# Will this change to a Trainium2 kernel pass its check?

The kernel runs 3 model parts in a row (persimmon, moonl, qwen317) on the 8 cores of one Trainium2 chip. It is written with Tile and Bass and kept as a source tree under src/, which a build step joins into one file. The check builds it, runs it in the instruction-level simulator with the race detector on, and compares the outputs with a reference. The source before the change passes.

## The change

~~~diff
--- a/src/common/attend.py
+++ b/src/common/attend.py
@@ -35,9 +35,11 @@
     def tiles(self, tiles, send):
         units = [Unit(t, h) for t in tiles for h in range(self.view.heads)]
         n = len(units)
-        last = self.view.maximum_last
+        last, filled = self.view.maximum_last, None
         for i in range(-2, n + 1):
-            filled = self.fillers.pop(0)(self.fill_banks.next()) if self.fillers and i >= FIRST_FILLER else None
+            copy, filled = filled, None
+            if self.fillers and i >= FIRST_FILLER:
+                filled = self.fillers.pop(0)(self.fill_banks.next())
             if i + 2 < n:
                 self.scores(units[i + 2])
             if 0 <= i + 1 < n and not last:
@@ -49,11 +51,13 @@
                 self.mix(units[i - 1])
             if 0 <= i + 1 < n and last:
                 self.soften(units[i + 1])
+            if copy:
+                copy()
             if self.chunks:
                 done.append(self.output(self.out_banks))
             if i >= 1 and units[i - 1].head == self.view.heads - 1:
                 self.collect(units[i - 1], send())
-            if filled:
+            if filled and i == n:
                 filled()
             yield done[-1] if done else None
         while self.chunks:
--- a/src/ending.py
+++ b/src/ending.py
@@ -34,7 +34,7 @@
         qwen317_plan.load_weights(job, [arrived])
     with job.section():
         gate_up.blocks(0, range(1, 3))
-        normed = middle.norm_rows(job, middle.sum_rows(job, 2, sum_banks))
+        normed = middle.norm_rows(job, middle.sum_rows(job, 2, m.ring(4, 5, 6, 7)))
         gated = gate_up.blocks(0, range(3, HIDDEN_BLOCKS))
         job.result([m.group0], [gated])
         gated = gate_up.blocks(1, range(HIDDEN_BLOCKS))
--- a/src/moonl/project.py
+++ b/src/moonl/project.py
@@ -82,21 +82,25 @@
         self.note("qr", half, self.turned)
         return full
     def arrange(self, half):
-        job, m, dve, tiles = self.job, self.job.mem, self.job.dve, HALVES[half]
+        job, m, tiles, marks = self.job, self.job.mem, HALVES[half], []
         latent, part = getattr(m, f"latent{half}"), slice(tiles[0], tiles[-1] + 1)
         job.touch(m.krT, m.latp)
         by_tile = lambda ap: ap.rearrange("p t (r i) -> p r t i", r=8)
         for k in range(LATENT_BLOCKS + 1):
             dst = m.latp[:, k, part, :] if k < LATENT_BLOCKS else m.krT[:, part, :]
-            moved = dve.tensor_copy(by_tile(dst), latent[:, :, k, :].rearrange("p r (t i) -> p r t i", i=16))
-        self.moved = job.V.tick(moved)
-        self.note("kr", half, self.moved)
-        job.result([latent], [self.moved])
+            src = latent[:, :, k, :].rearrange("p r (t i) -> p r t i", i=16)
+            if k % 2:
+                marks.append(job.A.tick(job.act.activation(by_tile(dst), src, Act.Copy)))
+            else:
+                marks.append(job.V.tick(job.dve.tensor_copy(by_tile(dst), src)))
+        self.moved = marks[:LATENT_BLOCKS]
+        self.note("kr", half, marks[-1])
+        job.result([latent], marks[-2:])
     def keys_values(self, half):
         job, m, pe, dve, act, tiles = self.job, self.job.mem, self.job.pe, self.job.dve, self.job.act, HALVES[half]
         part, width = slice(tiles[0], tiles[-1] + 1), 128 * len(tiles)
         job.touch(m.wlift, m.knT, m.v2, m.latp)
-        hold(pe, job.wlift_mark, self.moved)
+        hold(pe, job.wlift_mark, *self.moved)
         source = lambda k: m.latp[:, k, part, :].rearrange("p t c -> p (t c)")
         for h in range(HEADS):
             bank, full = self.columns(half, lambda k: m.wlift[:, k, 256 * h : 256 * h + PLAIN], LATENT_BLOCKS, source)
~~~

## Review

The change moves filler copies one round later in attend.py, swaps the bank ring of sum_rows in ending.py, and splits arrange between two engines in project.py. What order do the lines of attend.py set between fillers, chunks, output and collect in each round, and how are fill_banks drawn?

~~~text
$ cat -n src/common/attend.py | sed -n '1,80p'
1	from concourse import mybir
2	from src.common.arena import BF16, F32
3	from src.common.order import Ring, Slot, hold
4	Op, Act = mybir.AluOpType, mybir.ActivationFunctionType
5	AX = mybir.AxisListType
6	FIRST_FILLER = 5
7	def place(mem, prefix, at, phases):
8	    for i in range(2):
9	        mem.place(f"{prefix}probs{i}", (128, 768), BF16, at + 1536 * i, phases)
10	        mem.place(f"{prefix}probsT{i}", (128, 768), BF16, at + 3072 + 1536 * i, phases)
11	        mem.place(f"{prefix}mixT{i}", (128, 256), BF16, at + 6144 + 512 * i, phases)
12	    mem.place(f"{prefix}soft_room", (128, 8), F32, at + 7168, phases)
13	def advance(steps, n):
14	    for _ in range(n):
15	        assert next(steps) is None
16	def finish(steps):
17	    while (done := next(steps)) is None:
18	        pass
19	    return done
20	class Unit:
21	    def __init__(self, tile, head):
22	        self.tile, self.head, self.keys = tile, head, 128 * (tile + 1)
23	class Attention:
24	    def __init__(self, job, view):
25	        m = job.mem
26	        self.job, self.view = job, view
27	        self.score_banks = Ring([m.banks[0:2], m.banks[2:4]])
28	        self.flip_banks, self.mix_bank = m.ring(4, 5), m.banks[6]
29	        self.out_banks, self.late_banks, self.fill_banks = m.ring(7), m.ring(7, 0, 1, 2, 3), m.ring(1, 3)
30	        pair = lambda name: Ring([Slot(getattr(m, f"{view.prefix}{name}{i}")) for i in range(2)])
31	        self.probs, self.flips, self.mixes = pair("probs"), pair("probsT"), pair("mixT")
32	        self.room = getattr(m, f"{view.prefix}soft_room")
33	        self.rooms = Ring([self.room[:, 2 * i : 2 * i + 2] for i in range(4)])
34	        self.chunks, self.copies, self.fillers = [], [], []
35	    def tiles(self, tiles, send):
36	        units = [Unit(t, h) for t in tiles for h in range(self.view.heads)]
37	        n = len(units)
38	        last = self.view.maximum_last
39	        for i in range(-2, n + 1):
40	            filled = self.fillers.pop(0)(self.fill_banks.next()) if self.fillers and i >= FIRST_FILLER else None
41	            if i + 2 < n:
42	                self.scores(units[i + 2])
43	            if 0 <= i + 1 < n and not last:
44	                self.soften(units[i + 1])
45	            done = [self.output(self.out_banks)] if len(self.chunks) > 1 and self.view.chunks_a_step > 1 else []
46	            if 0 <= i < n:
47	                self.flip(units[i])
48	            if i >= 1:
49	                self.mix(units[i - 1])
50	            if 0 <= i + 1 < n and last:
51	                self.soften(units[i + 1])
52	            if self.chunks:
53	                done.append(self.output(self.out_banks))
54	            if i >= 1 and units[i - 1].head == self.view.heads - 1:
55	                self.collect(units[i - 1], send())
56	            if filled:
57	                filled()
58	            yield done[-1] if done else None
59	        while self.chunks:
60	            yield self.output(self.late_banks)
61	    def scores(self, u):
62	        job, pe = self.job, self.job.pe
63	        banks = self.score_banks.next()
64	        u.pair, u.banks = banks[0].pair, banks if u.keys > 512 else banks[:1]
65	        job.touch(u.pair, job.mem.table16, *self.view.operands[0])
66	        hold(pe, *(b.free for b in u.banks), *self.view.score_marks(u.tile))
67	        for start in range(0, u.keys, 512):
68	            stop = min(start + 512, u.keys)
69	            terms = self.view.score_terms(u.head, u.tile, slice(start, stop))
70	            for j, (q, k) in enumerate(terms):
71	                ends = stop < u.keys and j == len(terms) - 1
72	                pe.matmul(u.pair[:, start:stop], q, k, start=j == 0, stop=ends)
73	        u.scored = job.P.tick(pe.matmul(u.pair[:, u.keys - 128 : u.keys], job.ident, job.causal, start=False, stop=True))
74	    def soften(self, u):
75	        job = self.job
76	        u.probs, room = self.probs.next(), self.rooms.next()
77	        top, u.total = room[:, 0:1], room[:, 1:2]
78	        job.touch(u.pair, self.room, u.probs.t)
79	        u.p, s = u.probs.t[:, : u.keys], u.pair[:, : u.keys]
80	        hold(job.dve, u.scored)
~~~

The lines of attend.py read so far did not show who reads the marks of arrange. Which lines of src name moved, krT, latp, latent, or the class that owns arrange?

~~~text
$ grep -rnE '\.moved|krT|latp|latent[0-9{]|arrange\(half|\.arrange|Projection|LATENT_BLOCKS =|\"latent|fillers|fill_banks|FIRST_FILLER' src
src/ending.py:7:def fillers(job):
src/handover.py:34:    projection = project.Projection(job)
src/handover.py:40:    x.gather(m.latent0[:], lat[:])
src/handover.py:54:    x.gather(m.latent1[:], lat[:])
src/handover.py:63:        projection.arrange(0)
src/handover.py:74:        projection.arrange(1)
src/moonl/config.py:3:LATENT, LATENT_BLOCKS = 384, 3
src/moonl/project.py:31:class Projection:
src/moonl/project.py:36:        self.turned = self.moved = None
src/moonl/project.py:86:        latent, part = getattr(m, f"latent{half}"), slice(tiles[0], tiles[-1] + 1)
src/moonl/project.py:87:        job.touch(m.krT, m.latp)
src/moonl/project.py:90:            dst = m.latp[:, k, part, :] if k < LATENT_BLOCKS else m.krT[:, part, :]
src/moonl/project.py:92:        self.moved = job.V.tick(moved)
src/moonl/project.py:93:        self.note("kr", half, self.moved)
src/moonl/project.py:94:        job.result([latent], [self.moved])
src/moonl/project.py:98:        job.touch(m.wlift, m.knT, m.v2, m.latp)
src/moonl/project.py:99:        hold(pe, job.wlift_mark, self.moved)
src/moonl/project.py:100:        source = lambda k: m.latp[:, k, part, :].rearrange("p t c -> p (t c)")
src/moonl/project.py:113:                last = pe.matmul(bank.f32[:, :256], m.latp[:, k, t, :], values[:, k, :, PLAIN:], start=k == 0, stop=k == LATENT_BLOCKS - 1)
src/moonl/plan.py:22:    put("latent0", (128, 8, 4, 48), BF16, 39936, (5, 7))
src/moonl/plan.py:23:    put("latent1", (128, 8, 4, 32), BF16, 43008, (5, 7))
src/moonl/plan.py:25:    put("krT", (128, 5, 128), BF16, 47616, (7, 8))
src/moonl/plan.py:55:    put("latp", (128, 3, 5, 128), BF16, 173056, (7, 7))
src/moonl/attention.py:11:        self.operands = [m.qnT, m.knT, m.qrz, m.krT], [m.v2], [m.wo2]
src/moonl/attention.py:20:        return [plain, (m.qrz[:, head, tile, :], flat(m.krT[:])[:, keys])]
src/schedule.py:13:    buffers = [m.gathered0, m.gathered1, m.gathered2, m.tokens0, m.tokens1, m.latent0, m.latent1, m.partials3]
src/schedule.py:27:            units.fillers = ending.fillers(job)
src/schedule.py:29:            ending.run(job, units.read, units.fillers)
src/common/attend.py:6:FIRST_FILLER = 5
src/common/attend.py:29:        self.out_banks, self.late_banks, self.fill_banks = m.ring(7), m.ring(7, 0, 1, 2, 3), m.ring(1, 3)
src/common/attend.py:34:        self.chunks, self.copies, self.fillers = [], [], []
src/common/attend.py:40:            filled = self.fillers.pop(0)(self.fill_banks.next()) if self.fillers and i >= FIRST_FILLER else None
src/persimmon/opening.py:51:        marks = norm_in.arrange(self.job)
src/persimmon/opening.py:86:        self.arrange()
~~~

The grep shows arrange called at handover.py lines 63 and 74, and fillers built in ending.py and attached at schedule.py line 27. Old self.moved is read at project.py lines 93, 94 and 99: in the note for kr, in the result for latent and in the hold of PE. Open hazards: ScalarE reading latent without a wait; PSUM banks 1 and 3 kept open while score rounds use them. What do handover.py lines show about who waits before arrange?

~~~text
$ cat -n src/handover.py | sed -n '1,80p'
1	from src.common.attend import advance
2	from src.moonl import attention, enter, project
3	from src.moonl.config import HALVES, ORDER, WIDTH, rows
4	from src.persimmon import mlp, tail
5	from src.qwen317 import plan as qwen317_plan
6	def norm_entry(job, half):
7	    m = job.mem
8	    job.tail_marks[half] = tail.rows_out(job, HALVES[half], m.ring(6, 7))[-1:]
9	    own = getattr(m, f"rows{half}")[:, :WIDTH]
10	    return enter.norm(job, slice(0, rows(half)), own, job.tail_marks[half], m.entry_normed)
11	def first_half(job, banks):
12	    m, x = job.mem, job.exchange
13	    for t in range(5):
14	        out = job.send_rows()
15	        with job.section():
16	            if t == 3:
17	                project.widen_angles(job)
18	                attention.silence_copy(job)
19	            wait = job.up_ready, *job.wdn_marks
20	            if t == 4:
21	                copies, _ = mlp.down(job, t, out, banks, wait, range(2))
22	                normed = norm_entry(job, 0)
23	                copies += mlp.down(job, t, out, banks, wait, range(2, 4))[0]
24	            else:
25	                copies, _ = mlp.down(job, t, out, banks, wait)
26	            job.result([out], copies)
27	        x.scatter(getattr(m, f"recv{t}")[:], out[:])
28	    with job.section():
29	        own, flipped = enter.flip(job, 0, m.entry_normed, normed, "moonl_g_a", m.banks[4:6])
30	    x.gather(m.tokens0[:], own[:])
31	    return own, flipped
32	def second_half(job, banks, own, flipped):
33	    m, x, out = job.mem, job.exchange, job.send_rows()
34	    projection = project.Projection(job)
35	    with job.section():
36	        ready = enter.latent(job, 0, own, flipped, m.banks[6])
37	        first, _ = mlp.down(job, 5, out, banks, (), range(2))
38	        lat = enter.flip_latent(job, 0, ready, m.banks[7])
39	        job.touch(out)
40	    x.gather(m.latent0[:], lat[:])
41	    with job.section():
42	        normed = norm_entry(job, 1)
43	        rest, lowered = mlp.down(job, 5, out, banks, (), range(2, 4))
44	        job.result([out], [*first, *rest])
45	        own, flipped = enter.flip(job, 1, m.entry_normed, normed, "moonl_g_a", m.banks[4:6])
46	    x.gather(m.tokens1[:], own[:])
47	    x.scatter(m.recv5[:], out[:])
48	    with job.section():
49	        project.turn_tables(job, m.banks[4], [lowered])
50	        ready = enter.latent(job, 1, own, flipped, m.banks[6])
51	        asked = projection.queries(0)
52	        job.result([m.tokens0], [asked])
53	        lat = enter.flip_latent(job, 1, ready, m.banks[7])
54	    x.gather(m.latent1[:], lat[:])
55	    return projection
56	def down_and_entry(job):
57	    m, x, banks = job.mem, job.exchange, job.mem.ring(0, 1, 2, 3)
58	    job.tail_marks, job.normed2_read, job.latn_read = [None, None], None, None
59	    projection = second_half(job, banks, *first_half(job, banks))
60	    units = attention.begin(job, projection.marks)
61	    steps = units.tiles(ORDER, job.send_rows)
62	    with job.section():
63	        projection.arrange(0)
64	        projection.keys_values(0)
65	        advance(steps, 2)
66	        tail.rows_out(job, (5,), m.ring(4, 5, 7))
67	    pages = tail.pages(job)
68	    x.to_first(pages)
69	    with job.section():
70	        advance(steps, 2)
71	        projection.banks, projection.swap_banks = m.ring(0, 1, 7), m.ring(4)
72	        asked = projection.queries(1)
73	        job.result([m.tokens1], [asked])
74	        projection.arrange(1)
75	        full = projection.keys_values(1)
76	        qwen317_plan.load_small(job, [asked])
77	        qwen317_plan.load_keys(job, [full])
78	        qwen317_plan.load_output(job, [full])
79	    with job.tc.If(job.rank < 1):
80	        x.store(job.outs[0], pages, range(len(pages)))
~~~

The grep pointed at ending.py line 7 for the builder of fillers. Which function builds each filler, and which banks do sum_banks hold in contrast with ring 4 to 7?

~~~text
$ cat -n src/ending.py | sed -n '1,75p'
1	from src.common.warm import keep
2	from src.moonl import middle, mlp, tail
3	from src.moonl import plan as moonl_plan
4	from src.moonl.config import HIDDEN_BLOCKS, WIDTH
5	from src.qwen317 import attend, enter, finish, prepare, project
6	from src.qwen317 import plan as qwen317_plan
7	def fillers(job):
8	    job.key_marks = [None] * 8
9	    return [lambda bank, pair=pair: prepare.flip_keys(job, pair, bank) for pair in range(8)]
10	def run(job, attended, left):
11	    m, x = job.mem, job.exchange
12	    banks, sum_banks, flip_bank = m.ring(0, 1, 2, 3), m.ring(6, 7), m.banks[4]
13	    gate_up = mlp.GateUp(job)
14	    def down(*tiles):
15	        for t in tiles:
16	            out = job.send_rows()
17	            with job.section():
18	                copies, _ = mlp.down(job, t, out, banks, gate_up.ready)
19	                job.result([out], copies)
20	            if t == 4:
21	                x.stack_rows(m.recv5[:, :WIDTH], out[112:128, :WIDTH])
22	            x.scatter(getattr(m, f"recv{t}")[:, :WIDTH], out[:, :WIDTH])
23	    with job.section():
24	        normed = middle.norm_rows(job, middle.sum_rows(job, 1, sum_banks))
25	        for i, fill in enumerate(left):
26	            fill(m.banks[2 + i % 2])()
27	        keep(job, m.banks[7], 10)
28	        arrived = gate_up.blocks(0, range(1))
29	        own = middle.flip(job, 1, normed, m.banks[4:6])
30	        middle.split_tokens(job, normed)
31	    x.gather(m.group1[:], own[:])
32	    with job.section():
33	        moonl_plan.load_down(job, [arrived])
34	        qwen317_plan.load_weights(job, [arrived])
35	    with job.section():
36	        gate_up.blocks(0, range(1, 3))
37	        normed = middle.norm_rows(job, middle.sum_rows(job, 2, sum_banks))
38	        gated = gate_up.blocks(0, range(3, HIDDEN_BLOCKS))
39	        job.result([m.group0], [gated])
40	        gated = gate_up.blocks(1, range(HIDDEN_BLOCKS))
41	        job.result([m.group1], [gated])
42	        own = middle.flip(job, 2, normed, m.banks[4:6])
43	        enter.selections(job)
44	        prepare.tables(job)
45	    x.gather(m.group2[:], own[:])
46	    x.stack_rows(m.splits[:].rearrange("p j n -> p (j n)"), m.split_rows[16:32].rearrange("p j n -> p (j n)"))
47	    down(4, 0, 1)
48	    with job.section():
49	        gated = gate_up.blocks(2, range(HIDDEN_BLOCKS))
50	        job.result([m.group2], [gated])
51	        copies = enter.pick(job, m.recv5, m.splits, banks)
52	        qwen317_plan.load_values(job, [gated])
53	    down(2)
54	    with job.section():
55	        prepare.clear(job, [attended])
56	        enter.flip(job, copies, flip_bank)
57	        job.act.preload_act_table_set("natural_log_exp_and_others")
58	        enter.measure(job, copies)
59	        read = project.project(job, m.banks[5])
60	    down(3)
61	    with job.section():
62	        finish.clear(job, [read])
63	        scored = attend.scores(job, m.banks[6], flip_bank)
64	        softened = attend.soften(job, m.banks[6], scored)
65	        tail.rows_out(job, 0, banks)
66	        attend.flip_weights(job, flip_bank, softened)
67	        tail.rows_out(job, 1, banks)
68	    tiles, pages = tail.pages(job, (0, 1))
69	    x.to_first(pages)
70	    with job.tc.If(job.rank < 1):
71	        x.store(job.outs[1], pages, tiles)
72	    with job.section():
73	        mixed = attend.values(job, m.banks[7], flip_bank)
74	        tail.rows_out(job, 2, banks, slice(0, 1))
75	        finish.product(job, mixed, m.banks[5])
~~~

The lines showed fillers drawing banks 1 and 3 and score pairs 0:2 and 2:4, where a unit over 512 keys takes both banks; the filler function is prepare.flip_keys. What does flip_keys write, what do its holds wait on, and when is bank.free set?

~~~text
$ cat -n src/qwen317/prepare.py | sed -n '1,41p'
1	from concourse import mybir
2	from src.common.order import hold
3	from src.qwen317.config import SCALE
4	Op = mybir.AluOpType
5	def flip_keys(job, pair, bank):
6	    m, pe = job.mem, job.pe
7	    job.touch(m.kcache, m.table16, bank.pair)
8	    hold(pe, bank.free, job.kcache_marks[pair // 2])
9	    for i in range(8):
10	        src = m.kcache[:, 2 * pair + i // 4, 128 * (i % 4) : 128 * (i % 4) + 128]
11	        last = pe.transpose(bank.b16[:, 128 * i : 128 * i + 128], src, job.ident)
12	    full = job.P.tick(last)
13	    dst = m.kcache[:, 2 * pair : 2 * pair + 2, :].rearrange("p b k -> p (b k)")
14	    def copy():
15	        hold(job.act if pair % 2 else job.dve, full)
16	        if pair % 2:
17	            bank.free = job.A.tick(job.act.activation(dst, bank.b16, mybir.ActivationFunctionType.Copy))
18	        else:
19	            bank.free = job.V.tick(job.dve.tensor_copy(dst, bank.b16))
20	        job.key_marks[pair] = bank.free
21	    return copy
22	def tables(job):
23	    m, pool, G = job.mem, job.pool, job.G
24	    job.touch(m.gain3, m.angles3, m.turn3, m.pick, m.place3)
25	    hold(pool, *job.small3_marks)
26	    pool.tensor_copy(m.place3[:], m.pick[:, 2:])
27	    for j, scale in ((0, SCALE), (1, 1.0)):
28	        for part, sign in ((0, -scale), (1, scale)):
29	            to, other = slice(64 * part, 64 * part + 64), slice(64 - 64 * part, 128 - 64 * part)
30	            a, b = m.turn3[:, 0, j, to], m.turn3[:, 1, j, to]
31	            pool.tensor_tensor(a, m.gain3[:, j, to], m.angles3[:, 0, :], Op.mult)
32	            last = G.tick(pool.tensor_tensor(b, m.gain3[:, j, other], m.angles3[:, 1, :], Op.mult))
33	            hold(pool, last)
34	            pool.tensor_scalar(a, a, scale, None, Op.mult)
35	            job.turn3_ready = G.tick(pool.tensor_scalar(b, b, sign, None, Op.mult))
36	def clear(job, after):
37	    m, pool = job.mem, job.pool
38	    job.touch(m.spread_q, m.spread_p)
39	    hold(pool, *after)
40	    pool.memset(m.spread_q[:], 0.0)
41	    job.cleared = job.G.tick(pool.memset(m.spread_p[:], 0.0))
~~~

The earlier lines named ORDER and HALVES from moonl/config.py without values. Which order of tiles decides when a unit of more than 512 keys takes bank 1 or 3?

~~~text
$ cat -n src/moonl/config.py | sed -n '1,12p'
1	TOKENS, TILES, WIDTH, BLOCKS = 640, 5, 1536, 12
2	HEADS, PLAIN, TURNED, VALUE = 2, 128, 64, 128
3	LATENT, LATENT_BLOCKS = 384, 3
4	HIDDEN_BLOCKS = 4
5	HALVES = ((0, 1, 2), (3, 4))
6	ORDER = (0, 1, 4, 3, 2)
7	GROUPS = ((0, 1), (4,), (3, 2))
8	HIDDEN_PLACES = {0: 0, 1: 1, 3: 2, 2: 3, 4: 4}
9	EPS = 1e-6
10	SCALE = 0.093819419
11	def rows(half):
12	    return 16 * len(HALVES[half])
~~~

handover.py and ending.py call job.section and job.result, and flip_keys calls job.touch and ticks. What do these do in job.py, including waits for section inputs on each engine?

~~~text
$ cat -n src/common/job.py | sed -n '1,42p'
1	from contextlib import contextmanager
2	from src.common.arena import Arena
3	from src.common.exchange import Exchange
4	from src.common.order import Clock, hold
5	from src.common.stream import Stream
6	class Job:
7	    def __init__(self, tc, ins, outs):
8	        self.tc, self.nc, self.ins, self.outs = tc, tc.nc, ins, outs
9	        nc = tc.nc
10	        self.pe, self.dve, self.act, self.pool, self.sp = nc.tensor, nc.vector, nc.scalar, nc.gpsimd, nc.sync
11	        self.P, self.V, self.A, self.G = (Clock(tc, f"{n}_count") for n in ("pe", "dve", "act", "pool"))
12	        self.mem = Arena(nc)
13	        self.early, self.late = tc.alloc_semaphore("section_open"), tc.alloc_semaphore("section_result")
14	        self.stream = Stream(self, depth=12)
15	        self.exchange = Exchange(self)
16	        self.rank_on_act, self._rank = self.act.partition_id(), None
17	        self.done, self.results, self.sends = None, [], 0
18	    @property
19	    def rank(self):
20	        if self._rank is None:
21	            self._rank = self.sp.partition_id()
22	        return self._rank
23	    @contextmanager
24	    def section(self):
25	        self.done, self.results = {(self.early, 1): [], (self.late, 1): []}, []
26	        with self.tc.tile_critical(done=self.done):
27	            self.pe.nop().then_inc(self.early, 1)
28	            yield
29	            hold(self.pool, *self.results)
30	            self.pool.nop().then_inc(self.late, 1)
31	        self.done = None
32	    def send_rows(self):
33	        self.sends = self.sends % 3 + 1
34	        return getattr(self.mem, f"send{self.sends - 1}")
35	    def touch(self, *tensors):
36	        listed = self.done[self.early, 1]
37	        for t in tensors:
38	            if all(t.name != x.name for x in listed):
39	                listed.append(t[:])
40	    def result(self, tensors, marks):
41	        self.done[self.late, 1] += [t[:] for t in tensors]
42	        self.results += marks
~~~

The ending.py change gives middle.sum_rows a ring of banks 4 to 7 at line 37. How do sum_rows, norm_rows and flip in moonl/middle.py pass on banks and waits?

~~~text
$ cat -n src/moonl/middle.py | sed -n '1,52p'
1	from concourse import mybir
2	from src.common.flip import flip_rows
3	from src.common.fold import fold
4	from src.common.norms import inverse_root
5	from src.common.order import hold
6	from src.common.tables import column
7	from src.moonl import enter
8	from src.moonl.config import BLOCKS, EPS, WIDTH
9	Op, Act = mybir.AluOpType, mybir.ActivationFunctionType
10	PIECES = (((0, (0, 1), slice(0, 32)),), ((1, (1,), slice(0, 32)),), ((1, (0,), slice(0, 16)), (0, (2,), slice(32, 48))))
11	FLIPPED = ((32, slice(None)), (32, slice(1, 2)), (48, slice(0, 3, 2)))
12	def sum_rows(job, group, banks):
13	    m, summed = job.mem, []
14	    for half, tiles, part in PIECES[group]:
15	        x, res = getattr(m, f"rows{half}"), getattr(m, f"res2{half}")
16	        received = [getattr(m, f"recv{3 * half + j}") for j in tiles]
17	        job.touch(x, res)
18	        hold(job.dve, *job.tail_marks[half])
19	        places = [(j, r[:, :WIDTH]) for j, r in zip(tiles, received)]
20	        marks, read = fold(job, places, part.stop, range(WIDTH // 512), banks, x, res, None, part.start)
21	        job.result(received, [read])
22	        if group == 2:
23	            square = enter.mean_square(job, part, res, marks)
24	        else:
25	            measured = enter.measure(job, part, res, marks, m.middle_normed)
26	        summed.append((part, res))
27	    if group == 2:
28	        job.act.preload_act_table_set("natural_log_exp_and_others")
29	        both = m.room3[:48, :]
30	        measured = inverse_root(job, both[:, 1:2], both[:, 0:1], 1.0, EPS, square)
31	    return [(*each, measured) for each in summed]
32	def norm_rows(job, summed):
33	    job.touch(*(res for _, res, _ in summed))
34	    return [enter.scale(job, part, res, measured, job.mem.middle_normed) for part, res, measured in summed]
35	def flip(job, group, normed, banks):
36	    m, (rows, keep) = job.mem, FLIPPED[group]
37	    out = getattr(m, f"owngroup{group}")
38	    job.touch(m.middle_normed, m.vec_cols)
39	    block = lambda k: m.middle_normed[:rows, 128 * k : 128 * k + 128]
40	    gain = lambda k: column(job, "moonl_g_m", k)
41	    marks, job.normed2_read = flip_rows(job, block, rows, BLOCKS, banks, out, gain, None, normed, keep)
42	    job.result([out], marks)
43	    return out
44	def split_tokens(job, summed):
45	    m, act, dve = job.mem, job.act, job.dve
46	    job.touch(m.res21)
47	    hold(act, *summed)
48	    high = job.A.tick(act.activation(m.split_rows[:, 0, :], m.res21[:], Act.Copy))
49	    hold(dve, high)
50	    low = job.V.tick(dve.tensor_tensor(m.split_rows[:, 1, :], m.res21[:], m.split_rows[:, 0, :], Op.subtract))
51	    job.tail_marks[1] = [*job.tail_marks[1], low]
52	    job.result([m.split_rows], [low])
~~~

The moonl view given to Attention decides value marks and heads; attention.py line 20 showed krT in score terms. What do its score_marks and maximum_last say about waits on kr?

~~~text
$ cat -n src/moonl/attention.py | sed -n '1,36p'
1	from concourse import mybir
2	from src.common.attend import Attention
3	from src.common.order import hold
4	from src.moonl.config import HEADS, VALUE
5	class View:
6	    prefix, heads, chunks, chunks_a_step = "m_", HEADS, 3, 2
7	    dve_copies = maximum_last = True
8	    def __init__(self, job, marks):
9	        self.job, self.mem, self.marks = job, job.mem, marks
10	        m = job.mem
11	        self.operands = [m.qnT, m.knT, m.qrz, m.krT], [m.v2], [m.wo2]
12	        self.out_marks = (job.wo2_ready,)
13	    def score_marks(self, tile):
14	        upto = slice(0, tile + 1)
15	        return [self.marks["qn"][tile], self.marks["qr"][tile], self.job.qr_cleared, *self.marks["kn"][upto], *self.marks["kr"][upto]]
16	    def score_terms(self, head, tile, keys):
17	        m = self.mem
18	        flat = lambda t: t.rearrange("p t i -> p (t i)")
19	        plain = (m.qnT[:, head, tile, :], flat(m.knT[:, head])[:, keys])
20	        return [plain, (m.qrz[:, head, tile, :], flat(m.krT[:])[:, keys])]
21	    def value_marks(self, tile):
22	        return self.marks["v"][: tile + 1]
23	    def values(self, head, block):
24	        return self.mem.v2[:, block, VALUE * head : VALUE * head + VALUE]
25	    def mix_place(self, head):
26	        return slice(0, 128), slice(128 * head, 128 * head + 128)
27	    def out_weights(self, block, cut):
28	        return self.mem.wo2[:, block, cut]
29	def silence_copy(job):
30	    m = job.mem
31	    job.touch(m.wo2, m.odd_flag)
32	    hold(job.pool, job.wo2_mark, job.flag_mark)
33	    rows = m.wo2[:, 0, :]
34	    job.wo2_ready = job.G.tick(job.pool.tensor_scalar(rows, rows, m.odd_flag[:], None, mybir.AluOpType.mult))
35	def begin(job, marks):
36	    return Attention(job, View(job, marks))
~~~

The lines show arrange holding nothing before it reads latent. Whether ScalarE is stopped at section entry for the gathered latent depends on tile_critical. Where in the library is tile_critical defined, and which engines does it stop?

~~~text
$ grep -rnE 'def tile_critical|critical.*engine|engine.*critical' lib/concourse
(library or docs, not printed)
~~~

The sum_rows body passes its bank ring to fold in common/fold.py. How does fold draw banks, hold their free marks and order its accumulation, so that four banks instead of two can be judged?

~~~text
$ cat -n src/common/fold.py | sed -n '1,26p'
1	from concourse import mybir
2	from src.common.order import hold
3	from src.common.tables import adder
4	Op, Act = mybir.AluOpType, mybir.ActivationFunctionType
5	def fold(job, received, rows, chunks, banks, base, out, bias=None, first_row=0, by_act=None):
6	    pe, dve, marks, part = job.pe, job.dve, [], slice(first_row, rows)
7	    job.touch(job.mem.table16)
8	    for n in chunks:
9	        bank, cut = banks.next(), slice(512 * n, 512 * n + 512)
10	        job.touch(bank.pair)
11	        hold(pe, bank.free)
12	        if bias:
13	            pe.matmul(bank.f32[:rows, :], bias[0][:, :rows], bias[1][:, cut], start=True, stop=False)
14	        if by_act:
15	            pe.matmul(bank.f32[:rows, :], by_act[0], by_act[1][:, cut], start=not bias, stop=False)
16	        for at, (j, tile) in enumerate(received):
17	            first, ends = not (bias or by_act) and at == 0, at == len(received) - 1
18	            last = pe.matmul(bank.f32[:rows, :], adder(job, j, rows), tile[:, cut], start=first, stop=ends)
19	        full = job.P.tick(last)
20	        hold(job.act if by_act else dve, full)
21	        if by_act:
22	            bank.free = job.A.tick(job.act.activation(out[part, cut], bank.f32[part, :], Act.Copy))
23	        else:
24	            bank.free = job.V.tick(dve.tensor_tensor(out[part, cut], bank.f32[part, :], base[part, cut], Op.add))
25	        marks.append(bank.free)
26	    return marks, full
~~~

The fold lines hold and set bank.free, and the units give scores of tile 4 before round 5. The tile_critical definition was found at tile_rust.pyi line 849. What does its description say about engines that wait at entry and about tensors missing from the done lists?

~~~text
$ cat -n lib/concourse/tile_rust.pyi | sed -n '845,915p'
(library or docs, not printed)
~~~

Does the changed kernel pass the check?

## Verdict

1. Fillers: attend.py now copies one round later. Rounds 5 to 10 alternate banks 1 and 3; each copy sets bank.free (prepare.py 15-20) before that bank's next fill holds it. Tile 4 scores both banks in rounds 2 and 3, before round 5; later units have at most 512 keys and use the lower bank. Round 10 copies both, so six fillers run as before and two remain.
2. arrange: blocks 0 and 2 run on DVE, 1 and krT on ScalarE. The matmuls hold the marks of all three latp blocks, score_marks reads the kr mark, and the latent result holds the last mark of each engine. Tile makes ScalarE wait for the gathered latent.
3. sum_rows: fold holds and sets bank.free on each bank of the ring.

Forecast: passes.

## The check

~~~text
tile_stack_persimmon_moonl_qwen317.py: 43 modules, 2241 lines
Relative error of output 0 in the simulator: 3.856e-03
Relative error of output 1 in the simulator: 5.331e-03
Relative error of output 2 in the simulator: 5.058e-03
1 passed
~~~

## What the pass rests on

The check passed, so the drains possibly kept for round 10 did not fail it. The choice falls on the hold in keys_values of project.py, which now waits on marks of two engines. Does the kernel fail when PE holds the DVE mark of block 2 but not the ScalarE mark of block 1?

In project.py the hold of keys_values carries the marks of all three latp blocks. Blocks 0 and 2 are copied by DVE and block 1 by ScalarE. With the mark of block 2 alone, which also covers block 0 on the same DVE clock, PE can read block 1 of latp without any wait on the ScalarE copy. The write by ScalarE and the read by the first matmuls of PE should be reported as a data race.

~~~diff
--- a/src/moonl/project.py
+++ b/src/moonl/project.py
@@ -100,7 +100,7 @@
         job, m, pe, dve, act, tiles = self.job, self.job.mem, self.job.pe, self.job.dve, self.job.act, HALVES[half]
         part, width = slice(tiles[0], tiles[-1] + 1), 128 * len(tiles)
         job.touch(m.wlift, m.knT, m.v2, m.latp)
-        hold(pe, job.wlift_mark, *self.moved)
+        hold(pe, job.wlift_mark, self.moved[-1])
         source = lambda k: m.latp[:, k, part, :].rearrange("p t c -> p (t c)")
         for h in range(HEADS):
             bank, full = self.columns(half, lambda k: m.wlift[:, k, 256 * h : 256 * h + PLAIN], LATENT_BLOCKS, source)
~~~

Data race: the race detector names latp, with the ScalarE activation of block 1 writing and a PE matmul of keys_values reading, likely in the first half.

~~~text
tile_stack_persimmon_moonl_qwen317.py: 43 modules, 2241 lines
E   concourse.bass_interp.WorkerRaceCondition: Worker process crashed during simulation: 2 (exit code 1), 3 (exit code 1), 4 (exit code 1), 7 (exit code 1), 8 (exit code 1)
E   Worker 2 raised bass_rust.RaceCondition: Single-core race (core 1)
E   READ(timed_kernel/latp_221) without proper synchronization with prior op WRITE(timed_kernel/latp_221) which is Activation instruction #251, but this READ is only synchronized with Activation instructions through #244.
E   Prior Instruction I-4104 : ACT Activation wait:S[DMAHOSTGEN3_88]>=80 out=[dt.bfloat16@timed_kernel/latp_221_set+640:[[1920, 128], [16, 8], [128, 3], [1, 16]]] in=[dt.bfloat16@timed_kernel/latent0_182_set+48:[[1536, 128], [192, 8], [1, 48]], 0, 1, 0] func=ActivationFunctionType.Copy  update:S[act_count]++1 layer=timed_kernel
E   Current Instruction I-4111 :  PE Matmult out=[dt.float32@pair1_set+512:[[1024, 128], [1, 384]]] in=[dt.bfloat16@timed_kernel/latp_221_set+640:[[1920, 128], [1, 384]], dt.bfloat16@timed_kernel/wlift_188_set+512:[[1536, 128], [1, 128]]] start_tensor_calc=False stop_tensor_calc=False tile_size=(128, 128) tile_position=(0, 0)  layer=timed_kernel
E   Prior WRITE AP: PhysicalAccessPattern(ap=[[1920, 128], [16, 8], [128, 3], [1, 16]], offset=640, dtype=dt.bfloat16, dynamic_ap_info=None, memref='timed_kernel/latp_221', memsetref='timed_kernel/latp_221_set', shape_register=None, bass_ap=None)
E   Current READ AP: PhysicalAccessPattern(ap=[[1920, 128], [1, 384]], offset=640, dtype=dt.bfloat16, dynamic_ap_info=None, memref='timed_kernel/latp_221', memsetref='timed_kernel/latp_221_set', shape_register=None, bass_ap=None)
E   Shadow view of prior WRITE:1659
E   Shadow view of current READ:1663
E   Prior Instruction Traceback:
E     File "test_sim_stack_persimmon_moonl_qwen317.py", line 1161, in test_tile_stack_persimmon_moonl_qwen317
E       _rtest()
E     File "test_sim_stack_persimmon_moonl_qwen317.py", line 867, in test_tile_stack_persimmon_moonl_qwen317
E       _ret = tile_stack_persimmon_moonl_qwen317_kernel(tc, ins, outs)
E     File "src/main.py:9, in tile_stack_persimmon_moonl_qwen317_kernel
E       schedule__run(common_job__Job(tc, ins, outs))
E     File "src/schedule.py:26, in schedule__run
E       units, steps = handover__down_and_entry(job)
E     File "src/handover.py:63, in handover__down_and_entry
E       projection.arrange(0)
E     File "src/moonl/project.py:93, in arrange
E       marks.append(job.A.tick(job.act.activation(by_tile(dst), src, moonl_project__Act.Copy)))
E   Current Instruction Traceback:
E     File "test_sim_stack_persimmon_moonl_qwen317.py", line 1161, in test_tile_stack_persimmon_moonl_qwen317
E       _rtest()
E     File "test_sim_stack_persimmon_moonl_qwen317.py", line 867, in test_tile_stack_persimmon_moonl_qwen317
E       _ret = tile_stack_persimmon_moonl_qwen317_kernel(tc, ins, outs)
E     File "src/main.py:9, in tile_stack_persimmon_moonl_qwen317_kernel
E       schedule__run(common_job__Job(tc, ins, outs))
E     File "src/schedule.py:26, in schedule__run
E       units, steps = handover__down_and_entry(job)
E     File "src/handover.py:64, in handover__down_and_entry
E       projection.keys_values(0)
E     File "src/moonl/project.py:106, in keys_values
E       bank, full = self.columns(half, lambda k: m.wlift[:, k, 256 * h : 256 * h + moonl_config__PLAIN], moonl_config__LATENT_BLOCKS, source)
E     File "src/moonl/project.py:43, in columns
E       last = pe.matmul(bank.f32[:, :width], weights(k), source(k), start=k == 0, stop=k == blocks - 1)
E   caused by RuntimeError: in instruction I-4111: OpDebugInfo(OpDebugInfoData { op_name: None, tensorizer_id: None, filename: Some("tile_stack_persimmon_moonl_qwen317.py"), lineno: Some(1308), bass_funcname: Some("moonl_project__Projection.columns"), kernel_name: Some("test_tile_stack_persimmon_moonl_qwen317:timed_kernel"), 
E   (The other workers' errors are in this exception's `raised`, and on stderr.)
1 failed
~~~

## Why

In src/moonl/project.py the changed arrange copies blocks 0 and 2 of latp on DVE and block 1 on ScalarE, and keys_values makes PE hold the marks of all three. With that hold the changed kernel passed. With the mark of block 2 as the only latp mark, the race detector reported a race on core 1: a PE matmul of keys_values read latp at offset 640, synchronized with Activation through #244, while the write was #251. No run isolates the later filler copies in attend.py or the bank ring of sum_rows in ending.py; both stood in the version that passed. In these runs the PE reads of latp held where PE waited on marks covering the latp copies of each engine that wrote it, and failed where the ScalarE mark was dropped.

Read before the verdict: src/common/attend.py:1-80, src/handover.py:1-80, src/ending.py:1-75, src/qwen317/prepare.py:1-41, src/moonl/config.py:1-12, src/common/job.py:1-42, src/moonl/middle.py:1-52, src/moonl/attention.py:1-36, src/common/fold.py:1-26, lib/concourse/tile_rust.pyi:845-915.
